# Will this change to a Trainium2 kernel pass its check?

The kernel runs 3 model parts in a row (llama1b, internvit, internlm) on the 8 cores of one Trainium2 chip. It is written with Tile and Bass and kept as a source tree under src/, which a build step joins into one file. The check builds it, runs it in the instruction-level simulator with the race detector on, and compares the outputs with a reference. The source before the change passes.

## The change

~~~diff
--- a/src/common/stream.py
+++ b/src/common/stream.py
@@ -15,12 +15,12 @@
             self.n += 1
             e.sp.wait(*marks)
             if self.n > SHARING or s not in self.gates:
-                self.gates[s] = e.gate(f"load{self.n}", [self.tensors[s]])
+                self.gates[s] = e.gate(f"load{self.n:02d}", [self.tensors[s]])
             gate = self.gates[s]
             how = {} if key[0] == "x" or key in ("w_q", "w_kv", "w_o") else dict(max_dma_last_dim=2048)
             for i, (out, src) in enumerate(parts(self.tensors[s])):
                 if i and key == "w_q":
-                    gate = e.gate(f"load{self.n}b", [self.tensors[s]])
+                    gate = e.gate(f"load{self.n:02d}b", [self.tensors[s]])
                 e.nc.sync.dma_start(out=out, in_=src, **how).then_inc(gate.sem, 16)
                 self.mark[key] = self.mark[key, i] = gate.raise_by(16)
             self.slot_of[key] = s
--- a/src/internvit/down.py
+++ b/src/internvit/down.py
@@ -6,7 +6,7 @@
     a = e.arena
     w, part = view(e.stream.tensor("w2_down"), [4, 1024]), a.partM[:, SLOT[u], :]
     e.pe.wait(e.at["fold", 1], e.at["gelu", min(u, 1)])
-    free = [e.at["r5", "sent"], e.at["r6", "sent"]] if u else [e.at["2values", 4]]
+    free = [e.at["r4", "sent"], e.at["r5", "sent"]] if u else [e.at["2values", 4]]
     for q in range(2):
         cols = slice(512 * q, 512 * q + 512)
         pairs = [(a.hid2[:, j, 128 * u : 128 * u + 128], w[:, j, cols]) for j in range(4)]
--- a/src/llama/tail.py
+++ b/src/llama/tail.py
@@ -3,9 +3,9 @@
 from src.common.matmul import share
 from src.common.names import OP
 from src.llama.middle import ROWS
-PIECE_SLOT = (0, 1, 2, 3, 0, 1, 0)
-PIECE_SENT = ("l0", "l0", "l1", "l1", "r0", "r0", "r4")
-PIECE_SEND = ("r0", "r0", "r2", "r2", "r4", "r5", "r6")
+PIECE_SLOT = (0, 1, 2, 3, 2, 0, 1)
+PIECE_SENT = ("l0", "l0", "l1", "l1", "r2", "r0", "r0")
+PIECE_SEND = ("r0", "r0", "r2", "r2", "r4", "r5", "r5")
 LEFT_SENDS = ((0, 2), (2, 4), (4, 5))
 def down(e, t, q, dst, free=()):
     e.pe.wait(e.at["product", 7 if t < 3 else 15])
@@ -40,7 +40,8 @@
 def right(e, n):
     i, q = divmod(n, 2)
     dst = e.arena.partL[:, PIECE_SLOT[i], 512 * q : 512 * q + 512]
-    e.at["right", i, q] = down(e, max(i - 1, 0), 2 * min(i, 1) + q, dst, [e.at[PIECE_SENT[i], "sent"]])
+    free = [e.at[PIECE_SENT[i], "sent"], e.at["2values", 4] if i == 4 else None]
+    e.at["right", i, q] = down(e, max(i - 1, 0), 2 * min(i, 1) + q, dst, free)
 def send_right(e, lo, hi):
     a, s = e.arena, PIECE_SLOT[lo]
     after = [e.at["right", hi - 1, q] for q in range(2)] + [e.at["l1", "got"]]
--- a/src/orders.py
+++ b/src/orders.py
@@ -5,6 +5,7 @@
 HAND_OVER = "L1 L2 L3 L4 L5 a0 n0 R0 p0 r2 a1 n1 r3 r4 p1"
 LAYER2 = """
     r5 Q0 R3 b0 Q1 v0 S0 D0 S1 M0 S2 D1 T0 M1 D2 S3 T1 D3 S4 M2 D4 V0 M3 T2 V1 T3 X0 V2 M4 W0 X1 V3 T4 X2 W1 X3 V4 W2 X4
-    W3 W4 r8 N0 r9 r10 P0 r11 N1 r12 P1 U0 Y0 Y1 G0 r13 b1 U1 Z0 y0 U2 z0 U3 Y2 b2 G1 G2 G3 G4"""
-LAYER3 = "K0 Z1 b3 K1 Z2 b4 J0 J1 O0 O1 b5"
+    W3 W4 Y0 Y1 r8 N0 r9 r10 P0 b1 r11 N1 r12 P1 U0 G0 r13 U1 Z0 y0 U2 z0 U3 Y2 G1 G2 G3 G4 b2"""
+LAYER3 = "K0 Z1 b3 K1 Z2 b4"
+LAST = "J0 J1 O0 O1 b5"
 
--- a/src/schedule.py
+++ b/src/schedule.py
@@ -19,22 +19,25 @@
     consts.fill(e)
     rotary.load(e, 2)
     return loads[FIRST_LOADS:]
+def in_flight(*parts):
+    return [way + part for way in ("got_", "own_", "sent_") for part in parts]
 def run(tc, ins, outs):
     e = Env(tc, ins, outs)
     nc = tc.nc
     e.y = rank0.buffers(nc, BF)
     queues = {mybir.EngineType.SP, mybir.EngineType.Activation}
     with tc.manual_schedule(engines=queues):
-        with section(e, "layer1", ["load30", "load31"]):
+        with section(e, "main", ["load3", *in_flight("y0c", "y1a", "y1b")]):
             held = start(e)
             pid = nc.sync.partition_id()
             steps.run_early(e, orders.ATTENTION1 + " " + orders.HIDDEN, pid, held)
-        with section(e, "layer2", ["got_m", "sent_m1", "sent_m3", "got_h4", "load"]):
             steps.run_late(e, orders.HAND_OVER)
             steps.run_late(e, orders.LAYER2)
+            steps.run_late(e, orders.LAYER3)
         rank0.store(e, nc.sync, pid, 0)
-        with section(e, "layer3", [a + b for a in ("got_", "own_", "sent_") for b in ("y1b", "y2")]):
-            steps.run_late(e, orders.LAYER3)
         rank0.store(e, nc.sync, pid, 1)
-        rank0.store(e, nc.scalar, nc.scalar.partition_id(), 2)
+        act_pid = nc.scalar.partition_id()
+        with section(e, "last", in_flight("y2")):
+            steps.run_late(e, orders.LAST)
+        rank0.store(e, nc.scalar, act_pid, 2)
 
--- a/src/steps.py
+++ b/src/steps.py
@@ -57,7 +57,7 @@
 SENDS = {
     "L2": lambda e: tail.send_left(e, 0), "L4": lambda e: tail.send_left(e, 1), "L5": lambda e: tail.send_left(e, 2),
     "r3": lambda e: tail.send_right(e, 0, 2), "r7": lambda e: tail.send_right(e, 2, 4), "r9": lambda e: tail.send_right(e, 4, 5),
-    "r11": lambda e: tail.send_right(e, 5, 6), "r13": lambda e: tail.send_right(e, 6, 7),
+    "r13": lambda e: tail.send_right(e, 5, 7),
     "W0": lambda e: iv_attention.send(e, 0, 1), "W2": lambda e: iv_attention.send(e, 1, 3), "W4": lambda e: iv_attention.send(e, 3, 5),
     "G0": lambda e: iv_down.send(e, 0, 1), "G2": lambda e: iv_down.send(e, 1, 3), "G4": lambda e: iv_down.send(e, 3, 5),
 }
@@ -77,9 +77,10 @@
         e.stream.release("w2_qkvo", e.at["2part", 4, "pe"], e.at["h31", "got"])
     elif step == "r13":
         e.stream.release(("w_down", 0), e.at["down"])
+        e.stream.release(("w_down", 2), e.at["down"])
         e.exchange.credit("hid free", [e.arena.h4T[:], e.arena.recv4[:]], [e.at["down"]])
     elif step == "z0":
-        for j in (2, 4, 6):
+        for j in (4, 6):
             e.stream.release(("w_down", j), e.at["down"], e.at["h4", "got"])
     elif step == "Y2":
         lm_down.clear(e)
~~~

## Review

The diff rewires PIECE_SLOT, PIECE_SENT and PIECE_SEND in src/llama/tail.py, so partL slots are reused in a different order. Which tile does each right piece overwrite, and which send mark guards it, in the whole of that file?

~~~text
$ cat -n src/llama/tail.py | sed -n '1,75p'
1	from src.common import rows
2	from src.common.stream import view
3	from src.common.matmul import share
4	from src.common.names import OP
5	from src.llama.middle import ROWS
6	PIECE_SLOT = (0, 1, 2, 3, 0, 1, 0)
7	PIECE_SENT = ("l0", "l0", "l1", "l1", "r0", "r0", "r4")
8	PIECE_SEND = ("r0", "r0", "r2", "r2", "r4", "r5", "r6")
9	LEFT_SENDS = ((0, 2), (2, 4), (4, 5))
10	def down(e, t, q, dst, free=()):
11	    e.pe.wait(e.at["product", 7 if t < 3 else 15])
12	    pairs = []
13	    for j in range(8):
14	        key = ("w_down", j - j % 2)
15	        w = view(e.stream.tensor(key), [2, 2048])[:, j % 2, 512 * q : 512 * q + 512]
16	        pairs.append((e.arena.hid[:, j, 128 * t : 128 * t + 128], w, e.stream.mark[key]))
17	    e.at["down"], done = share(e, pairs, dst, (e.act, e.dve)[q % 2], free)
18	    return done
19	def left(e, t):
20	    for q in range(2):
21	        e.at["left", t, q] = down(e, t, q, e.arena.partL[:, t - 1, 512 * q : 512 * q + 512])
22	def send_left(e, i):
23	    a, (lo, hi) = e.arena, LEFT_SENDS[i]
24	    e.exchange.send(f"l{i}", a.recvL[:, lo:hi, :], a.partL[:, lo:hi, :], [a.recvL, a.partL], [e.at["left", hi, q] for q in range(2)], **rows.BY_ROWS)
25	def clear(e):
26	    e.pool.wait(e.at["columns", 1])
27	    for lo in (32, 96):
28	        e.pool.settle()
29	        e.at["y0 clear"] = e.pool.mark(e.nc.gpsimd.memset(e.arena.y0[lo : lo + 32, 0:1024], 0.0))
30	    e.pool.settle()
31	def sum_left(e, half):
32	    nc, a, dve, rw = e.nc, e.arena, e.dve, ROWS[half]
33	    dve.wait(e.at["y0 clear"])
34	    banks, cols = [e.banks.next(e.pe) for _ in range(2)], [slice(512 * q, 512 * q + 512) for q in range(2)]
35	    pieces = lambda q: [(t, a.recvL[:, t - 1, cols[q]], e.at[f"l{(t - 1) // 2}", "got"]) for t in ((1, 2), (3, 4, 5))[half]]
36	    marks = rows.gather(e, *((b, q, pieces(q)) for q, b in enumerate(banks)))
37	    for q, b in enumerate(banks):
38	        dve.wait(marks[q])
39	        b.free = e.at["y0", half, q] = dve.mark(nc.vector.tensor_tensor(out=a.y0[rw, cols[q]], in0=b.f[rows.home(rw, q), :], in1=a.x1[rw, cols[q]], op=OP.add))
40	def right(e, n):
41	    i, q = divmod(n, 2)
42	    dst = e.arena.partL[:, PIECE_SLOT[i], 512 * q : 512 * q + 512]
43	    e.at["right", i, q] = down(e, max(i - 1, 0), 2 * min(i, 1) + q, dst, [e.at[PIECE_SENT[i], "sent"]])
44	def send_right(e, lo, hi):
45	    a, s = e.arena, PIECE_SLOT[lo]
46	    after = [e.at["right", hi - 1, q] for q in range(2)] + [e.at["l1", "got"]]
47	    e.exchange.send(f"r{lo}", a.recvR[:, lo:hi, :], a.partL[:, s : s + hi - lo, :], [a.recvR, a.partL], after, **rows.BY_ROWS)
48	def sum_right(e, i):
49	    nc, a, dve = e.nc, e.arena, e.dve
50	    rw, side = (slice(0, 16), *ROWS)[i], min(i, 1)
51	    piece = lambda t, q: (t, a.recvR[:, t + side, 512 * q : 512 * q + 512], e.at[PIECE_SEND[t + side], "got"])
52	    banks = [e.banks.next(e.pe) for _ in range(2)]
53	    marks = rows.gather(e, *((b, q, [piece(t, q) for t in ((0,), (0, 1, 2), (3, 4, 5))[i]]) for q, b in enumerate(banks)))
54	    dve.wait(*e.at["normed2", 0], *e.at["normed2", 1])
55	    for q, b in enumerate(banks):
56	        out = slice(1024 * side + 512 * q, 1024 * side + 512 * q + 512)
57	        dve.wait(marks[q])
58	        b.free = e.at["y0 right", i] = dve.mark(nc.vector.tensor_tensor(out=a.y0[rw, out], in0=b.f[rows.home(rw, q), :], in1=a.x1[rw, out], op=OP.add))
~~~

The listing, from before the change, has pieces 4, 5 and 6 in partL slots 0, 1 and 0; the diff puts them in slots 2, 0 and 1, guarded by r2 and r0, with a possible None in the free list. From the diff's src/orders.py hunk: in which order do the right pieces, sends and later steps now run?

~~~text
$ cat -n src/orders.py | sed -n '1,20p'
1	ATTENTION1 = """
2	    F0 Q0 F1 R0 F2 Q1 H0 F3 S0 R1 Q2 D0 H1 F4 M0 R2 Q3 H2 S1 S2 D1 T0 M1 Q4 R3 D2 H3 V0 M2 T1 X0 S3 D3 V1 T2 R4 W0 X1 V2 W1 X2 F5 W2
3	    Q5 H4 S4 R5 M3 D4 T3 H5 A0 V3 E0 M4 S5 B0 D5 T4 X3 M5 V4 T5 X4 W3 V5 W4 X5 W5"""
4	HIDDEN = "G0 G1 G2 A1 E1 G3 B1 G4 G5 G6 G7 I0 I1 I2 I3 I4 I5 I6 I7"
5	HAND_OVER = "L1 L2 L3 L4 L5 a0 n0 R0 p0 r2 a1 n1 r3 r4 p1"
6	LAYER2 = """
7	    r5 Q0 R3 b0 Q1 v0 S0 D0 S1 M0 S2 D1 T0 M1 D2 S3 T1 D3 S4 M2 D4 V0 M3 T2 V1 T3 X0 V2 M4 W0 X1 V3 T4 X2 W1 X3 V4 W2 X4
8	    W3 W4 r8 N0 r9 r10 P0 r11 N1 r12 P1 U0 Y0 Y1 G0 r13 b1 U1 Z0 y0 U2 z0 U3 Y2 b2 G1 G2 G3 G4"""
9	LAYER3 = "K0 Z1 b3 K1 Z2 b4 J0 J1 O0 O1 b5"
~~~

Besides that order, the diff's src/steps.py hunk adds a release of w_down 2 at r13, takes it out of z0, and replaces the sends at r11 and r13 by one send of pieces 5 and 6 at r13. What does each step letter call, and what does it release or credit?

~~~text
$ cat -n src/steps.py | sed -n '1,80p'
1	from src.common import consts, rank0, vectors, warm
2	from src.internlm import down as lm_down
3	from src.internlm import front as lm_front
4	from src.internlm import tail as lm_tail
5	from src.internlm import up as lm_up
6	from src.internvit import attention as iv_attention
7	from src.internvit import down as iv_down
8	from src.internvit import fold as iv_fold
9	from src.internvit import front as iv_front
10	from src.internvit import middle as iv_middle
11	from src.internvit import project as iv_project
12	from src.internvit import tail as iv_tail
13	from src.internvit import up as iv_up
14	from src.llama import attention, front, hidden, middle, rotary, tail
15	EARLY = {
16	    "F": front.columns, "Q": front.project, "R": rotary.products, "H": rotary.heads, "S": attention.scores, "D": attention.maxima,
17	    "M": attention.max_rows, "T": attention.weights, "V": attention.values, "X": attention.columns, "W": attention.output,
18	    "A": middle.residual, "E": middle.scale, "B": middle.spread, "G": lambda e, j: hidden.run(e, 0, j), "I": lambda e, j: hidden.run(e, 1, j),
19	}
20	LATE = {
21	    "L": tail.left, "a": tail.sum_left, "n": iv_front.norm, "p": iv_front.spread, "R": lambda e, i: (tail.right(e, 2 * i), tail.right(e, 2 * i + 1)), "r": tail.right, "Y": tail.sum_right,
22	    "Q": iv_project.run, "v": iv_project.value_rows, "S": iv_attention.scores, "D": iv_attention.maxima, "M": iv_attention.max_rows,
23	    "T": iv_attention.weights, "V": iv_attention.values, "X": iv_attention.columns, "W": iv_attention.output,
24	    "N": iv_middle.norm, "P": iv_middle.spread, "U": iv_up.run, "G": iv_down.run, "Z": iv_tail.run,
25	    "b": rank0.part, "w": warm.keep, "y": lm_front.norm, "z": lm_front.spread, "K": lm_up.run, "J": lm_down.run, "O": lm_tail.run,
26	}
27	EXP, GELU, SILU = "natural_log_exp_and_others", "gelu_apprx_tanh_and_others", "silu_and_others"
28	def after_early(e, step, pid, held):
29	    if step in ("F0", "F1", "F2"):
30	        rotary.load(e, 3 + int(step[1]))
31	    if step == "Q0":
32	        consts.picker(e)
33	    elif step == "Q1":
34	        consts.bias_rows(e)
35	    elif step == "F1":
36	        vectors.load_biases(e)
37	        vectors.load_gains(e, [n for n in vectors.GAINS if n != "llama1b_g_a"], e.nc.sync)
38	    elif step == "W0":
39	        middle.own(e, pid)
40	        vectors.turn_biases(e)
41	    elif step in ("B0", "B1"):
42	        now = held[:4] if step == "B0" else held[4:]
43	        e.sp.wait(e.at["h" + step[1], "got"])
44	        e.stream.want(*now)
45	    elif step == "W5":
46	        through = [lane.last() for lane in (e.pe, e.act, e.dve, e.pool)]
47	        e.stream.join(12, *through)
48	        e.stream.join(13, *through)
49	    elif step == "I0":
50	        tail.clear(e)
51	        iv_fold.run(e, 0, [e.at["columns", 1]])
52	    elif step == "I4":
53	        iv_fold.run(e, 1, [e.at["fold", 0]])
54	    elif step == "I7":
55	        e.at["hTB free"] = e.pe.last()
56	        e.nc.scalar.preload_act_table_set(EXP)
57	SENDS = {
58	    "L2": lambda e: tail.send_left(e, 0), "L4": lambda e: tail.send_left(e, 1), "L5": lambda e: tail.send_left(e, 2),
59	    "r3": lambda e: tail.send_right(e, 0, 2), "r7": lambda e: tail.send_right(e, 2, 4), "r9": lambda e: tail.send_right(e, 4, 5),
60	    "r11": lambda e: tail.send_right(e, 5, 6), "r13": lambda e: tail.send_right(e, 6, 7),
61	    "W0": lambda e: iv_attention.send(e, 0, 1), "W2": lambda e: iv_attention.send(e, 1, 3), "W4": lambda e: iv_attention.send(e, 3, 5),
62	    "G0": lambda e: iv_down.send(e, 0, 1), "G2": lambda e: iv_down.send(e, 1, 3), "G4": lambda e: iv_down.send(e, 3, 5),
63	}
64	TABLES = {"N1": GELU, "G0": EXP, "y0": GELU, "U3": SILU}
65	def after_late(e, step):
66	    halves = {"R": f"r{2 * int(step[1:]) + 1}"}.get(step[0], step)
67	    if halves in SENDS:
68	        SENDS[halves](e)
69	    if step in TABLES:
70	        e.nc.scalar.preload_act_table_set(TABLES[step])
71	    if step == "L2":
72	        iv_front.ones(e)
73	        iv_fold.biases(e)
74	    elif step == "P0":
75	        e.exchange.credit("part2 free", [e.arena.h3Tb[:]], [e.at[o, "sent"] for o in ("o20", "o21", "o23")])
76	    elif step == "P1":
77	        e.stream.release("w2_qkvo", e.at["2part", 4, "pe"], e.at["h31", "got"])
78	    elif step == "r13":
79	        e.stream.release(("w_down", 0), e.at["down"])
80	        e.exchange.credit("hid free", [e.arena.h4T[:], e.arena.recv4[:]], [e.at["down"]])
~~~

Pieces 4 to 6 run at r8 to r13, and the diff's order puts Y0, Y1 ahead of r8; the listing of src/steps.py stops before release z0. The diff guards slot 2 by 2values and r2. Where are partL, partM, y0 and their neighbours placed, and who else names them?

~~~text
$ grep -rnE 'partL|partM|\by0\b|recvR|recvM|2values|normed2|\.place\(|\.over\(' src
src/llama/tail.py:21:        e.at["left", t, q] = down(e, t, q, e.arena.partL[:, t - 1, 512 * q : 512 * q + 512])
src/llama/tail.py:24:    e.exchange.send(f"l{i}", a.recvL[:, lo:hi, :], a.partL[:, lo:hi, :], [a.recvL, a.partL], [e.at["left", hi, q] for q in range(2)], **rows.BY_ROWS)
src/llama/tail.py:29:        e.at["y0 clear"] = e.pool.mark(e.nc.gpsimd.memset(e.arena.y0[lo : lo + 32, 0:1024], 0.0))
src/llama/tail.py:33:    dve.wait(e.at["y0 clear"])
src/llama/tail.py:39:        b.free = e.at["y0", half, q] = dve.mark(nc.vector.tensor_tensor(out=a.y0[rw, cols[q]], in0=b.f[rows.home(rw, q), :], in1=a.x1[rw, cols[q]], op=OP.add))
src/llama/tail.py:42:    dst = e.arena.partL[:, PIECE_SLOT[i], 512 * q : 512 * q + 512]
src/llama/tail.py:47:    e.exchange.send(f"r{lo}", a.recvR[:, lo:hi, :], a.partL[:, s : s + hi - lo, :], [a.recvR, a.partL], after, **rows.BY_ROWS)
src/llama/tail.py:51:    piece = lambda t, q: (t, a.recvR[:, t + side, 512 * q : 512 * q + 512], e.at[PIECE_SEND[t + side], "got"])
src/llama/tail.py:54:    dve.wait(*e.at["normed2", 0], *e.at["normed2", 1])
src/llama/tail.py:58:        b.free = e.at["y0 right", i] = dve.mark(nc.vector.tensor_tensor(out=a.y0[rw, out], in0=b.f[rows.home(rw, q), :], in1=a.x1[rw, out], op=OP.add))
src/internvit/down.py:7:    w, part = view(e.stream.tensor("w2_down"), [4, 1024]), a.partM[:, SLOT[u], :]
src/internvit/down.py:9:    free = [e.at["r5", "sent"], e.at["r6", "sent"]] if u else [e.at["2values", 4]]
src/internvit/down.py:18:    recv, at = (a.recv2, lo) if lo else (a.recvM, 0)
src/internvit/down.py:20:    e.exchange.send(f"m{lo}", recv[:, at : at + hi - lo, :], a.partM[:, s : s + hi - lo, :], [recv, a.partM], after, **BY_ROWS)
src/internvit/tail.py:6:    pe.wait(e.at["y0 right", 0])
src/internvit/tail.py:8:    recv = a.recv2 if i else a.recvM
src/internvit/tail.py:10:    marks = rows.gather(e, *((b, q, todo(q), (a.bias49, a.y0[:, cols[q]])) for q, b in enumerate(banks)))
src/internvit/front.py:5:    e.at["normed2", half] = layer_norm(e, e.arena.y0, HALF_ROWS[half], [e.at["y0", half, q] for q in range(2)], [e.at["columns", 1], e.at["y0", half, 1]])
src/internvit/front.py:9:    spreading.run(e, [f"h2{half}"], rw, e.at["normed2", half], "internvit_g_a", "internvit_b_a", [(*take, hs[:])], dst, hs, [e.at["l0", "got"]])
src/internvit/fold.py:21:    gate = e.gate("bias rows", [a.y0, a.brow])
src/internvit/fold.py:22:    e.act.wait(e.at["fold", 0], e.at["fold", 1], e.at["y0 clear"])
src/internvit/fold.py:24:        e.nc.scalar.dma_start(out=a.y0[48 + i : 49 + i, 0:1024], in_=a.brow[32 * i : 32 * i + 1, :]).then_inc(gate.sem, 16)
src/internvit/middle.py:14:    marks = rows.gather(e, *((b, flip(q), pieces(q), (a.biased, a.y0[:, cols[q]])) for q, b in enumerate(banks)))
src/internlm/down.py:6:    e.pool.wait(e.at["y0 right", 2])
src/internlm/tail.py:11:        lane.wait(marks[q], *(e.at["y0 right", i] for i in range(3)))
src/common/rank0.py:7:    ("y0a", 0, [(1, 3, LEFT), (3, 6, LEFT)], [("y0", half, q) for half in range(2) for q in range(2)]),
src/common/rank0.py:8:    ("y0b", 0, [(0, 3, RIGHT), (0, 1, LEFT)], [("y0 right", 0), ("y0 right", 1)]),
src/common/rank0.py:9:    ("y0c", 0, [(3, 6, RIGHT)], [("y0 right", 2)]),
src/common/places.py:20:    "y0": (TOP + 10784, [128, 2048], BF),
src/common/places.py:52:    "partL": (TOP + 61984, [128, 5, 1024], BF),
src/common/places.py:54:    "recvR": (TOP + 22048, [128, 7, 1024], BF),
src/common/places.py:71:    "recvM": (TOP + 46624, [128, 1, 1024], BF),
src/common/places.py:72:    "partM": (TOP + 61984, [128, 5, 1024], BF),
src/steps.py:64:TABLES = {"N1": GELU, "G0": EXP, "y0": GELU, "U3": SILU}
src/orders.py:8:    W3 W4 r8 N0 r9 r10 P0 r11 N1 r12 P1 U0 Y0 Y1 G0 r13 b1 U1 Z0 y0 U2 z0 U3 Y2 b2 G1 G2 G3 G4"""
~~~

partL and partM share one offset, and src/internvit/middle.py line 14 feeds y0 into gather, while Y0 at src/llama/tail.py line 58 writes rows 0 to 15 of columns 0 to 1023. Which rows of y0 does N0 read through a.biased, and does it wait on Y0?

~~~text
$ cat -n src/internvit/middle.py | sed -n '1,30p'
1	from src.common import rows
2	from src.common.names import AF
3	from src.common.norm import layer_norm
4	from src.internvit import spread as spreading
5	ROWS = (slice(0, 32), slice(0, 112))
6	PIECES = ([(0, "o20")], [(0, "o20"), (1, "o21"), (2, "o21"), (3, "o23"), (4, "o23")])
7	def norm(e, i):
8	    nc, a, act = e.nc, e.arena, e.act
9	    rw, ready, banks = ROWS[i], [], [e.banks.next(e.pe) for _ in range(2)]
10	    cols = [slice(512 * q, 512 * q + 512) for q in range(2)]
11	    e.pe.wait(e.at["bias row"], e.at["bias rows"])
12	    flip = lambda q: i == 0 and q == 1
13	    pieces = lambda q: [(u + 1, a.recv2[:, u, cols[q]], e.at[name, "got"]) for u, name in PIECES[i]]
14	    marks = rows.gather(e, *((b, flip(q), pieces(q), (a.biased, a.y0[:, cols[q]])) for q, b in enumerate(banks)))
15	    for q, b in enumerate(banks):
16	        act.wait(marks[q])
17	        b.free = act.mark(nc.scalar.activation(out=a.x1b[rw, cols[q]], in_=b.f[rows.home(rw, flip(q)), :], func=AF.Copy))
18	        ready.append(b.free)
19	    e.at["x1b", i] = b.free
20	    e.at["normed3", i] = layer_norm(e, a.x1b, rw, ready, [e.at["turned h21"], e.at.get("turned h30") if i else None])
21	def spread(e, i):
22	    a = e.arena
23	    dst, src = (a.h3Tb, a.hs3b) if i else (a.h3Ta, a.hs3a)
24	    takes = [(32, 48, src[:, :, 0:16]), (64, 112, src[:, :, 16:64])] if i else [(16, 32, src[:])]
25	    spreading.run(e, ["h31a", "h31"] if i else ["h30"], ROWS[i], e.at["normed3", i], "internvit_g_m", "internvit_b_m", takes, dst, src, [e.at["part2 free"]] if i else [])
~~~

N0 waits on the bias marks and piece arrivals, and reads every row of y0 columns 0 to 1023, including rows that Y0 now rewrites before it. From src/common/rows.py: does gather wait for an eviction on the vector engine, and how much of the y0 operand does it read?

~~~text
$ cat -n src/common/rows.py | sed -n '1,60p'
1	BY_ROWS = dict(rearrange="R (S i) t n -> S (R i) t n", i=16)
2	def first_row(t):
3	    return 64 * (t // 3) + 16 * (t % 3)
4	def home(rows, flip=False):
5	    return slice(rows.start ^ 64, (rows.stop - 1 ^ 64) + 1) if flip else rows
6	def gather(e, *sums):
7	    a, todo = e.arena, [[] for _ in range(4)]
8	    for bank, flip, pieces, *base in sums:
9	        mine = {}
10	        for t, src, *marks in pieces:
11	            r = first_row(t) ^ (64 * flip)
12	            mine.setdefault(r // 32, []).append((a.pick[:, 96 - r % 32 : 128 - r % 32], src, marks))
13	        for g, picks in mine.items():
14	            own = 32 * (g ^ (2 * flip))
15	            chain = [(m[:, own : own + 32] if m.shape[1] > 32 else m[:, 0:32], x, ()) for m, x in base] + picks
16	            for i, (lhsT, rhs, marks) in enumerate(chain):
17	                todo[g].append((bank, lhsT, rhs, marks, i == 0, i == len(chain) - 1))
18	    last = {}
19	    for i in range(max(map(len, todo))):
20	        for g in range(4):
21	            if i < len(todo[g]):
22	                bank, lhsT, rhs, marks, start, stop = todo[g][i]
23	                e.pe.wait(*marks)
24	                last.pop(bank, None)
25	                last[bank] = e.nc.tensor.matmul(out=bank.f[32 * g : 32 * g + 32, :], lhsT=lhsT, rhs=rhs, start=start, stop=stop)
26	    marks = {bank: e.pe.mark(ins) for bank, ins in last.items()}
27	    return [marks[bank] for bank, *_ in sums]
~~~

gather adds no mark to the y0 operand and reads every partition of it, so the bank rotation alone could order N0's reads after Y0's vector write. How many banks does the rotation hold, what does Banks.next wait on, and how does share accept the None that right now passes?

~~~text
$ grep -rnE 'class |def next|def share|Banks\(|BANKS|\.banks\b.*=|range\([5-8]\)|\.free\b|for .* in free|\*free|def wait|is not None|is None' src/common
src/common/mix.py:17:    dve.wait(dve.mark(nc.vector.reciprocal(out=inv, in_=o[:, :, 64:65])), e.at.get((c.tag + "mixT", t - 2)), *free)
src/common/mix.py:18:    b.free = e.at[c.tag + "mix", t] = dve.mark(nc.vector.tensor_tensor(out=getattr(a, c.mix)[:, t % 2], in0=o[:, :, 0:64], in1=inv.broadcast_to([128, c.heads, 64]), op=OP.mult))
src/common/mix.py:26:    b.free = e.at[c.tag + "mixed", t] = dve.mark(dve.copy(mixT[:, t % 2], b.b[:, 0 : 128 * n].rearrange("p (j n) -> p j n", j=n)))
src/common/turn.py:14:        b.free = evacuate(b, k0, turn(e, b, [block[rows, k0 + k, :] for k in range(8)]))
src/common/turn.py:15:    return b.free
src/common/turn.py:21:    if bias is None:
src/common/norm.py:16:    dve.wait(m, *free)
src/common/norm.py:19:    act.wait(m, *free)
src/common/norm.py:23:    act.wait(ready, *free)
src/common/norm.py:24:    dve.wait(ready, *free)
src/common/warm.py:7:    b.free = e.pe.mark(ins)
src/common/warm.py:12:    b.free = e.pe.mark(ins)
src/common/config.py:3:class Attention:
src/common/arena.py:3:class Arena:
src/common/banks.py:2:class Bank:
src/common/banks.py:4:        self.f, self.b, self.free = ap, ap.bitcast(BF), None
src/common/banks.py:5:class Banks:
src/common/banks.py:8:        self.ring, self.n = [Bank(self.tensor[:, i, :]) for i in range(8)], 0
src/common/banks.py:9:    def next(self, lane):
src/common/banks.py:11:        assert b.free != "held", f"bank {self.n % 8} is taken again before its reader is known"
src/common/banks.py:13:        lane.wait(b.free)
src/common/banks.py:14:        b.free = "held"
src/common/stream.py:2:class Stream:
src/common/stream.py:5:        self.queue, self.free, self.slot_of, self.mark, self.n = [], [(s, ()) for s in range(now)], {}, {}, 0
src/common/stream.py:12:        while self.queue and self.free:
src/common/stream.py:14:            s, marks = self.free.pop(0)
src/common/stream.py:32:        self.free.append((self.slot_of[key], marks))
src/common/stream.py:35:        self.free.append((slot, marks))
src/common/lanes.py:1:class Lane:
src/common/lanes.py:12:    def wait(self, *marks):
src/common/lanes.py:14:            if m is not None and self.seen.get(m[0].num, 0) < m[1]:
src/common/lanes.py:19:class Gate:
src/common/vectors.py:34:    b.free = e.at["biases"] = e.dve.mark(e.nc.vector.tensor_copy(out=a.cols[:, 0:8], in_=b.b[:, 0:8]))
src/common/env.py:7:class Env:
src/common/env.py:16:        self.banks = Banks(nc)
src/common/matmul.py:8:def share(e, pairs, dst, lane, free=()):
src/common/matmul.py:12:    lane.wait(done, *free)
src/common/matmul.py:13:    b.free = lane.mark(lane.copy(dst, b.f[0:rows, 0 : dst.shape[1]]))
src/common/matmul.py:14:    return done, b.free
src/common/matmul.py:18:    act.wait(mg, *free_silu)
(51 lines in all)
~~~

The ring holds eight banks and Banks.next waits on the mark kept in b.free, None is skipped by Lane.wait, and share's free marks stop the copying lane, not PE. One open matter is N0's y0 read. In src/internvit/fold.py: which writes stand behind "bias row" and "bias rows"?

~~~text
$ cat -n src/internvit/fold.py | sed -n '1,45p'
1	from src.common.stream import view
2	from src.common.names import OP
3	def run(e, i, free):
4	    nc, a, pool = e.nc, e.arena, e.pool
5	    ls, b, key = (("ls_a", "b_o", "w2_qkvo"), ("ls_m", "b_down", "w2_down"))[i]
6	    gate, row = e.gate(ls, [a.flat, a.brow]), a.brow[32 * i : 32 * i + 1, :]
7	    e.sp.wait(*free)
8	    nc.sync.dma_start(out=a.flat[:], in_=e.ins["internvit_" + ls][:].unsqueeze(0).broadcast_to([128, 1024])).then_inc(gate.sem, 16)
9	    gate.raise_by(16)
10	    nc.sync.dma_start(out=row, in_=e.ins["internvit_" + b][:].unsqueeze(0)).then_inc(gate.sem, 16)
11	    pool.wait(gate.raise_by(16), e.stream.mark[key])
12	    w = e.stream.tensor(key)
13	    w = view(w, [4, 1024]) if i else w[:, 3072:4096].unsqueeze(1)
14	    pool.settle()
15	    pool.mark(nc.gpsimd.tensor_tensor(out=w, in0=w, in1=a.flat[:].unsqueeze(1).broadcast_to([128, w.shape[1], 1024]), op=OP.mult))
16	    pool.settle()
17	    e.at["fold", i] = pool.mark(nc.gpsimd.tensor_tensor(out=row, in0=row, in1=a.flat[32 * i : 32 * i + 1, :], op=OP.mult))
18	    pool.settle()
19	def biases(e):
20	    a = e.arena
21	    gate = e.gate("bias rows", [a.y0, a.brow])
22	    e.act.wait(e.at["fold", 0], e.at["fold", 1], e.at["y0 clear"])
23	    for i in range(2):
24	        e.nc.scalar.dma_start(out=a.y0[48 + i : 49 + i, 0:1024], in_=a.brow[32 * i : 32 * i + 1, :]).then_inc(gate.sem, 16)
25	        e.at["bias row"] = gate.raise_by(16)
~~~

fold.py line 24 writes only rows 48 and 49, and those marks say nothing of Y0; the partition count of a.biased was not shown. What are the sizes and offsets in src/common/places.py of biased, y0, x1 and the tiles over the partL slots?

~~~text
$ grep -rnE 'TOP|biased|bias49|END' src/common
src/common/arena.py:2:from src.common.places import END, LATE, PLAN, SLOT, TOP
src/common/arena.py:6:        assert start + END <= nc.sbuf_usable_end
src/common/arena.py:8:        self.slots = [place(f"slot{i}", at, [128, SLOT // 2], BF) for i, at in enumerate([*range(0, TOP, SLOT), *LATE])]
src/common/consts.py:28:    pool.wait(pool.mark(diagonal(nc, a.bias49[:], one, [[0, 32]], base=-49)))
src/common/consts.py:32:    e.at["bias rows"] = pool.mark(nc.gpsimd.tensor_tensor(out=groups(a.biased[:]), in0=ident, in1=ones, op=OP.add))
src/common/places.py:4:TOP = SLOT * SLOTS
src/common/places.py:5:LATE = (TOP + 96448, TOP + 104640)
src/common/places.py:7:    "ident": (TOP, [128, 128], BF),
src/common/places.py:8:    "mask": (TOP + 256, [128, 128], BF),
src/common/places.py:9:    "pick": (TOP + 512, [128, 208], BF),
src/common/places.py:10:    "cols": (TOP + 928, [128, 8], F32),
src/common/places.py:11:    "gains": (TOP + 960, [128, 80], BF),
src/common/places.py:12:    "z": (TOP + 1312, [128, 2, 4, 65], BF),
src/common/places.py:13:    "small": (TOP + 2368, [128, 48], F32),
src/common/places.py:14:    "eps": (TOP + 2560, [128, 1], F32),
src/common/places.py:15:    "small2": (TOP + 112832, [128, 64], F32),
src/common/places.py:16:    "biased": (TOP + 113088, [128, 128], BF),
src/common/places.py:17:    "bias49": (TOP + 113344, [128, 32], BF),
src/common/places.py:18:    "x1": (TOP + 2592, [128, 2048], F32),
src/common/places.py:19:    "own": (TOP + 10784, [128, 2048], BF),
src/common/places.py:20:    "y0": (TOP + 10784, [128, 2048], BF),
src/common/places.py:21:    "xn": (TOP + 14880, [128, 2048], BF),
src/common/places.py:22:    "junk": (TOP + 14880, [128, 2048], BF),
src/common/places.py:23:    "xn2": (TOP + 14880, [128, 1024], BF),
src/common/places.py:24:    "brow": (TOP + 16928, [33, 1024], BF),
src/common/places.py:25:    "hs": (TOP + 18976, [128, 2, 16, 48], BF),
src/common/places.py:26:    "vecrows": (TOP + 18976, [128, 128], BF),
src/common/places.py:27:    "hs2a": (TOP + 18976, [128, 8, 32], BF),
src/common/places.py:28:    "hs2b": (TOP + 19488, [128, 8, 48], BF),
src/common/places.py:29:    "hs3a": (TOP + 20256, [128, 8, 16], BF),
src/common/places.py:30:    "hs3b": (TOP + 20512, [128, 8, 64], BF),
src/common/places.py:31:    "hs4": (TOP + 21536, [128, 16, 16], BF),
src/common/places.py:32:    "blank": (TOP + 22048, [128, 512], BF),
src/common/places.py:33:    "hTA": (TOP + 22048, [128, 8, 768], BF),
src/common/places.py:34:    "silu": (TOP + 34336, [128, 2, 384], F32),
src/common/places.py:35:    "pT": (TOP + 37408, [128, 2, 6, 4, 128], BF),
src/common/places.py:36:    "part": (TOP + 49696, [128, 3, 2048], BF),
src/common/places.py:37:    "recvA": (TOP + 61984, [128, 3, 2048], BF),
src/common/places.py:38:    "recvB": (TOP + 74272, [128, 3, 2048], BF),
src/common/places.py:39:    "xT": (TOP + 86560, [128, 2, 16, 128], BF),
(81 lines in all)
~~~

It showed a.biased as 128 by 128, so N0 contracts all y0 partitions; of the tiles over the partL slots it showed recvA and stopped before the later ones. Lane.wait in src/common/lanes.py decides whether PE is held behind Y0's vector write. Are marks explicit lane counts, and does any automatic order arise?

~~~text
$ cat -n src/common/lanes.py | sed -n '1,60p'
1	class Lane:
2	    def __init__(self, tc, eng, name):
3	        self.eng, self.name, self.sem, self.count, self.seen = eng, name, tc.alloc_semaphore(name), 0, {}
4	    def mark(self, ins):
5	        ins.then_inc(self.sem, 1)
6	        self.count += 1
7	        return self.sem, self.count
8	    def last(self):
9	        return self.sem, self.count
10	    def settle(self):
11	        self.wait(self.last())
12	    def wait(self, *marks):
13	        for m in marks:
14	            if m is not None and self.seen.get(m[0].num, 0) < m[1]:
15	                self.eng.wait_ge(*m)
16	                self.seen[m[0].num] = m[1]
17	    def copy(self, out, in_):
18	        return (self.eng.copy if self.name == "act" else self.eng.tensor_copy)(out=out, in_=in_)
19	class Gate:
20	    def __init__(self, tc, name, tensors):
21	        self.name, self.sem, self.count, self.tensors = name, tc.alloc_semaphore(name), 0, tensors
22	    def raise_by(self, n):
23	        self.count += n
24	        return self.sem, self.count
~~~

Marks are explicit counts and Lane.wait is the means shown, so N0 stays unordered after Y0. Still open from the diff: how section picks semaphores by prefix such as load3, and which partM slot each down piece takes. What do their definitions say, and which tiles lie over partL?

~~~text
$ grep -rnE 'def section|startswith|alloc_semaphore|free_semaphore|release_semaphore|^SLOT|PIECE_SENT =|TOP \+ (61984|6[2-9][0-9]{3}|7[0-3][0-9]{3})|def gate|section\(e|live|keep\b|drain|\.clear\(' src
src/llama/tail.py:7:PIECE_SENT = ("l0", "l0", "l1", "l1", "r0", "r0", "r4")
src/internvit/down.py:4:SLOT = (4, 0, 1, 2, 3)
src/schedule.py:28:        with section(e, "layer1", ["load30", "load31"]):
src/schedule.py:32:        with section(e, "layer2", ["got_m", "sent_m1", "sent_m3", "got_h4", "load"]):
src/schedule.py:36:        with section(e, "layer3", [a + b for a in ("got_", "own_", "sent_") for b in ("y1b", "y2")]):
src/common/warm.py:8:def keep(e, n):
src/common/sections.py:4:def section(e, name, in_flight=()):
src/common/sections.py:6:    e.gates.clear()
src/common/sections.py:7:    e.stream.touched.clear()
src/common/sections.py:8:    e.arena.touched.clear()
src/common/sections.py:12:        on_its_own = [g for g in e.gates if g.name.startswith(tuple(in_flight))]
src/common/lanes.py:3:        self.eng, self.name, self.sem, self.count, self.seen = eng, name, tc.alloc_semaphore(name), 0, {}
src/common/lanes.py:21:        self.name, self.sem, self.count, self.tensors = name, tc.alloc_semaphore(name), 0, tensors
src/common/env.py:19:    def gate(self, name, tensors):
src/common/places.py:3:SLOT, SLOTS = 8192, 12
src/common/places.py:37:    "recvA": (TOP + 61984, [128, 3, 2048], BF),
src/common/places.py:52:    "partL": (TOP + 61984, [128, 5, 1024], BF),
src/common/places.py:53:    "recvL": (TOP + 72224, [128, 5, 1024], BF),
src/common/places.py:64:    "p2T": (TOP + 66080, [128, 2, 5, 2, 128], BF),
src/common/places.py:66:    "recv2": (TOP + 72224, [128, 5, 1024], BF),
src/common/places.py:72:    "partM": (TOP + 61984, [128, 5, 1024], BF),
src/steps.py:25:    "b": rank0.part, "w": warm.keep, "y": lm_front.norm, "z": lm_front.spread, "K": lm_up.run, "J": lm_down.run, "O": lm_tail.run,
src/steps.py:50:        tail.clear(e)
src/steps.py:85:        lm_down.clear(e)
~~~

SLOT puts down piece 0 in slot 4, pieces 1 and 2 in slots 0 and 1, pieces 3 and 4 in slots 2 and 3; p2T lies over slots 2 to 4. The section merge is still open. What does src/common/sections.py wait for, and which in-flight gates may the new prefixes exempt?

~~~text
$ cat -n src/common/sections.py | sed -n '1,45p'
1	from contextlib import contextmanager
2	from src.common.lanes import Gate
3	@contextmanager
4	def section(e, name, in_flight=()):
5	    before = {lane.name: lane.count for lane in e.lanes}
6	    e.gates.clear()
7	    e.stream.touched.clear()
8	    e.arena.touched.clear()
9	    done = {}
10	    with e.tc.tile_critical(name=name, done=done):
11	        yield
12	        on_its_own = [g for g in e.gates if g.name.startswith(tuple(in_flight))]
13	        for g in e.gates:
14	            if g in on_its_own:
15	                done[g.sem, g.count] = [t[:] for t in g.tensors]
16	            elif all(lane.seen.get(g.sem.num, 0) < g.count for lane in e.lanes):
17	                e.sp.wait((g.sem, g.count))
18	        placed = [t[:] for t in e.arena.touched.values()]
19	        wide = [*placed, e.banks.tensor[:], *(e.stream.tensors[s][:] for s in sorted(e.stream.touched))]
20	        for lane in e.lanes:
21	            if lane is e.pool or lane is e.sp:
22	                waited = [g for g in e.gates if g not in on_its_own and lane.seen.get(g.sem.num, 0) >= g.count]
23	                covered = {t.name: t for g in waited for t in g.tensors}
24	                tensors = [t[:] for t in covered.values()]
25	            else:
26	                tensors = wide
27	            if lane.count > before[lane.name]:
28	                lane.settle()
29	            elif lane is not e.sp:
30	                continue
31	            end = Gate(e.tc, f"{name}_{lane.name}", tensors)
32	            lane.eng.sem_inc(end.sem, 1)
33	            done[end.raise_by(1)] = end.tensors
~~~

sections.py lines 12 to 17 exempt the gates whose prefixes match and let SP wait for those others whose count no lane has waited for, so no ordering of y0 arises there inside a section. The refusal risk of the section merge and the early w_down release stay open. Does the check report the unordered y0 accesses of Y0 and N0 as a data race?

## Verdict

1. The change moves Y0 and Y1 from after P1 to before N0, permutes partL slots, releases w_down 2 earlier and merges sections.
2. Y0 (tail.py lines 50, 56, 58) makes the vector engine write y0[0:16, 0:1024].
3. N0 (middle.py line 14) gives gather the base (biased, y0[:, cols]). biased is [128, 128] (places.py line 16), so PE reads all y0 partitions of columns 0 to 1023, rows 0 to 15 included.
4. Before, N0 and N1 stood ahead of Y0 on PE, and Y0's vector write waits for its own later PE marks, so the reads came first.
5. Now the write comes first. N0 waits for the bias marks and the o20 arrival; gather adds no mark to the base (rows.py line 15). After Y0, Y1 and r8, N0 takes the sixth and seventh bank counted from Y0's first of eight, so neither is a Y0 bank. Lanes use explicit counts. iv_tail line 6 does wait for "y0 right" 0; N0 does not.
6. Slots: pieces 5 and 6 wait r0, piece 4 waits r2 and 2values because p2T covers slot 2; internvit down pieces 1 to 4 wait r4 and r5, which covers slots 2, 0 and 1. None is skipped by Lane.wait.
7. Open: the w_down 2 release without h4, and the section merge. The unordered y0 read weighs most.

Forecast: data race.

## The check

~~~text
tile_stack_llama1b_internvit_internlm.py: 50 modules, 1386 lines
E   concourse.bass_interp.WorkerRaceCondition: Worker process crashed during simulation: 2 (exit code 1), 5 (exit code 1), 6 (exit code 1), 8 (exit code 1)
E   Worker 2 raised bass_rust.RaceCondition: Single-core race (core 1)
E   READ(timed_kernel/y0_121) without proper synchronization with prior op WRITE(timed_kernel/y0_121) which is DVE instruction #201, but this READ is only synchronized with DVE instructions through #199.
E   Prior Instruction I-5142 : DVE TensorTensor wait:S[pe]>=242 out=[dt.bfloat16@timed_kernel/y0_121_set:[[2048, 16], [1, 512]]] in=[dt.float32@banks_set:[[4096, 16], [1, 512]], dt.float32@timed_kernel/x1_119_set:[[2048, 16], [1, 512]]] op=AluOpType.add  update:S[dve]++1 layer=timed_kernel
E   Current Instruction I-5170 :  PE Matmult wait:S[bias rows]>=32 out=[dt.float32@banks_set+2560:[[4096, 32], [1, 512]]] in=[dt.bfloat16@timed_kernel/y0_121_set:[[2048, 128], [1, 512]], dt.bfloat16@timed_kernel/biased_117_set:[[128, 128], [1, 32]]] start_tensor_calc=True stop_tensor_calc=False tile_size=(128, 32) tile_position=(0, 0)  layer=timed_kernel
E   Prior WRITE AP: PhysicalAccessPattern(ap=[[2048, 16], [1, 512]], offset=0, dtype=dt.bfloat16, dynamic_ap_info=None, memref='timed_kernel/y0_121', memsetref='timed_kernel/y0_121_set', shape_register=None, bass_ap=None)
E   Current READ AP: PhysicalAccessPattern(ap=[[2048, 128], [1, 512]], offset=0, dtype=dt.bfloat16, dynamic_ap_info=None, memref='timed_kernel/y0_121', memsetref='timed_kernel/y0_121_set', shape_register=None, bass_ap=None)
E   Shadow view of prior WRITE:1705
E   Shadow view of current READ:1724
E   Prior Instruction Traceback:
E     File "test_sim_stack_llama1b_internvit_internlm.py", line 1161, in test_tile_stack_llama1b_internvit_internlm
E       _rtest()
E     File "test_sim_stack_llama1b_internvit_internlm.py", line 867, in test_tile_stack_llama1b_internvit_internlm
E       _ret = tile_stack_llama1b_internvit_internlm_kernel(tc, ins, outs)
E     File "src/main.py:6, in tile_stack_llama1b_internvit_internlm_kernel
E       schedule__run(tc, ins, outs)
E     File "src/schedule.py:35, in schedule__run
E       steps__run_late(e, orders__LAYER2)
E     File "src/steps.py:93, in steps__run_late
E       steps__LATE[step[0]](e, int(step[1:]))
E     File "src/llama/tail.py:59, in llama_tail__sum_right
E       b.free = e.at["y0 right", i] = dve.mark(nc.vector.tensor_tensor(out=a.y0[rw, out], in0=b.f[common_rows__home(rw, q), :], in1=a.x1[rw, out], op=common_names__OP.add))
E   Current Instruction Traceback:
E     File "test_sim_stack_llama1b_internvit_internlm.py", line 1161, in test_tile_stack_llama1b_internvit_internlm
E       _rtest()
E     File "test_sim_stack_llama1b_internvit_internlm.py", line 867, in test_tile_stack_llama1b_internvit_internlm
E       _ret = tile_stack_llama1b_internvit_internlm_kernel(tc, ins, outs)
E     File "src/main.py:6, in tile_stack_llama1b_internvit_internlm_kernel
E       schedule__run(tc, ins, outs)
E     File "src/schedule.py:35, in schedule__run
E       steps__run_late(e, orders__LAYER2)
E     File "src/steps.py:93, in steps__run_late
E       steps__LATE[step[0]](e, int(step[1:]))
E     File "src/internvit/middle.py:14, in internvit_middle__norm
E       marks = common_rows__gather(e, *((b, flip(q), pieces(q), (a.biased, a.y0[:, cols[q]])) for q, b in enumerate(banks)))
E     File "src/common/rows.py:25, in common_rows__gather
E       last[bank] = e.nc.tensor.matmul(out=bank.f[32 * g : 32 * g + 32, :], lhsT=lhsT, rhs=rhs, start=start, stop=stop)
E   caused by RuntimeError: in instruction I-5170: OpDebugInfo(OpDebugInfoData { op_name: None, tensorizer_id: None, filename: Some("tile_stack_llama1b_internvit_internlm.py"), lineno: Some(363), bass_funcname: Some("common_rows__gather"), kernel_name: Some("test_tile_stack_llama1b_internvit_internlm:timed_kernel"), 
E   (The other workers' errors are in this exception's `raised`, and on stderr.)
1 failed
~~~

## Finding the cause

The check answered yes: it reports a race on y0, the vector write at src/llama/tail.py against the PE read at src/internvit/middle.py line 14, known only through DVE instruction 199 while the write is 201. Does a PE wait on the mark "y0 right" 0 cure it, and does anything else in the merged sections then fail?

The message names DVE instruction 201, a tensor_tensor write of y0 rows 0 to 15, columns 0 to 511 (sum_right in src/llama/tail.py), and PE matmul I-5170, which reads 128 partitions of the same columns from offset 0 and is synchronized with DVE through 199. The read is N0: src/internvit/middle.py line 14 passes a.y0 as the base, and src/common/rows.py line 15 gives the base no marks. Line 11 of middle.py waits for the bias marks alone. The src/orders.py hunk of the change sets it off by placing Y0 before N0. In the old order Y0 followed N1, and its write waited for a PE mark later than both reads.

~~~diff
--- a/src/internvit/middle.py
+++ b/src/internvit/middle.py
@@ -8,7 +8,7 @@
     nc, a, act = e.nc, e.arena, e.act
     rw, ready, banks = ROWS[i], [], [e.banks.next(e.pe) for _ in range(2)]
     cols = [slice(512 * q, 512 * q + 512) for q in range(2)]
-    e.pe.wait(e.at["bias row"], e.at["bias rows"])
+    e.pe.wait(e.at["bias row"], e.at["bias rows"], e.at["y0 right", 0])
     flip = lambda q: i == 0 and q == 1
     pieces = lambda q: [(u + 1, a.recv2[:, u, cols[q]], e.at[name, "got"]) for u, name in PIECES[i]]
     marks = rows.gather(e, *((b, flip(q), pieces(q), (a.biased, a.y0[:, cols[q]])) for q, b in enumerate(banks)))
~~~

The race on y0 should disappear, since the mark of the second Y0 write also covers the first on the same engine, and PE then reads y0 after both. The check likely passes; the earlier w_down 2 release and the section merge are the places where another fault could likely still show.

~~~text
tile_stack_llama1b_internvit_internlm.py: 50 modules, 1386 lines
Relative error of output 0 in the simulator: 4.035e-03
Relative error of output 1 in the simulator: 5.367e-03
Relative error of output 2 in the simulator: 6.607e-03
1 passed
~~~

## Why

In src/orders.py the change places Y0 before N0. Y0 (sum_right in src/llama/tail.py) makes the vector engine write y0 rows 0 to 15, columns 0 to 1023. N0 (src/internvit/middle.py line 14) has PE read the same columns over 128 partitions, and src/common/rows.py line 15 attaches no mark to that operand. Worker 2 raised RaceCondition: the write was DVE instruction 201, but the read was synchronized only through 199. Adding e.at["y0 right", 0] to the PE wait in middle.py line 11 was the sole edit, and the check then passed with the rest of the change kept.

In these runs Y0's write and N0's read held where the read stood on PE ahead of the gather whose mark the write awaits, or where PE awaited the write's mark; they failed where Y0 came first in the order and N0 had no such wait.

Read before the verdict: src/llama/tail.py:1-75, src/orders.py:1-20, src/steps.py:1-80, src/internvit/middle.py:1-30, src/common/rows.py:1-60, src/internvit/fold.py:1-45, src/common/lanes.py:1-60, src/common/sections.py:1-45.
